# Will this change to a Trainium2 kernel pass its check?

The kernel runs 3 model parts in a row (swinl, vae, smol135) on the 8 cores of one Trainium2 chip. It is written with Tile and Bass and kept as a source tree under src/, which a build step joins into one file. The check builds it, runs it in the instruction-level simulator with the race detector on, and compares the outputs with a reference. The source before the change passes.

## The change

~~~diff
--- a/src/schedule.py
+++ b/src/schedule.py
@@ -140,19 +140,20 @@
     total = {r: sum(s.get(r, 0) for s in sent) for r in range(v_config.IN)}
     return lambda: settle(k, cc, gone, total, [key_board.whole(), value_board.whole()])
 GAPS = dict(
-    projected=(2, 0),
+    projected=(0, 1),
     selected=(0, 0),
-    turned=(2, 0),
-    queued=(2, 0),
-    scored=(1, 0),
+    turned=(0, 2),
+    queued=(0, 0),
+    scored=(3, 0),
     raised=(1, 0),
     weighted=(0, 0),
-    valued=(0, 4),
-    sent=(4, 3),
-    summed=(4, 0),
-    added=(3, 0),
-    hidden=(1, 2),
-    parted=(6, 0),
+    valued=(2, 0),
+    mixed=(0, 4),
+    sent=(5, 0),
+    summed=(0, 0),
+    added=(1, 0),
+    hidden=(3, 0),
+    parted=(11, 0),
 )
 def smol(k, settle_positions):
     work = Filler({name: pieces for name, (pieces, _) in GAPS.items()})
@@ -160,7 +161,7 @@
     def gap(name):
         work.gap(name)
         if count := GAPS[name][1]:
-            consts.warm(k, k.ps("v_pTp").bitcast(F32), count)
+            consts.warm(k, k.ps("v_s1")[:], count)
     every = own.tray(k).whole()
     with block(k, [k.sb("m_mixes")[:], k.sb("m_parts")[:], every], 2 + len(own.SENDERS)) as cc:
         mixes_landed, parts_landed, *rows_landed = cc.sems
@@ -178,6 +179,7 @@
         m_attend.mix(k, cc, mixes_landed)
         k.step("m_mlp")
         m_qkv.tokens(k)
+        gap("mixed")
         gap("sent")
         k.nc.scalar.preload_act_table_set("silu_and_others")
         m_mlp.project(k, gap)
--- a/src/vae/own.py
+++ b/src/vae/own.py
@@ -31,7 +31,7 @@
     score = [each(lambda k, j, i=i: _products(k, i, j), range(2)) for i in range(2)]
     low, soft = each(_maximum, range(2)), each(_weights, range(2))
     scale, turned = each(_scale, range(2)), each(_turn, range(2))
-    out = [*score[0], *score[1], low[0], soft[0], low[1], soft[1], scale[0], turned[0], scale[1], turned[1]]
+    out = [*score[0], low[0], soft[0], *score[1], low[1], soft[1], scale[0], turned[0], scale[1], turned[1]]
     out += each(_sums, range(KT)) + each(_mix, range(KT))
     return out + each(_project, range(KT)) + each(_rows, range(2))
 def _halves(k, i):
~~~

## Review

The change alters the GAPS table, the tile that warm writes (v_pTp to v_s1), adds a gap after m_qkv.tokens, and reorders pieces in own.py. What does src/schedule.py do around these lines?

~~~text
$ cat -n src/schedule.py | sed -n '125,204p'
125	        tail.part(k, cc, parts_landed)
126	        own.fetch_keys(k, key_board)
127	        stream.behind(k.sb("v_part"))
128	        own.stage_values(k, value_board)
129	        keys.drain()
130	        own.queries(k)
131	        tail.base(k)
132	        busy(1)
133	        tail.combine(k, lambda: k.nc.vector.memset(gate, 0.0), busy)
134	        k.nc.gpsimd.memset(gate, 0.0)
135	        k.step("m_pre")
136	        sent.append(share(k, cc, value_board, values_landed, gone))
137	    own.fetch_values(k, value_board)
138	    s_store.store(k, rows)
139	    settle_rows()
140	    total = {r: sum(s.get(r, 0) for s in sent) for r in range(v_config.IN)}
141	    return lambda: settle(k, cc, gone, total, [key_board.whole(), value_board.whole()])
142	GAPS = dict(
143	    projected=(2, 0),
144	    selected=(0, 0),
145	    turned=(2, 0),
146	    queued=(2, 0),
147	    scored=(1, 0),
148	    raised=(1, 0),
149	    weighted=(0, 0),
150	    valued=(0, 4),
151	    sent=(4, 3),
152	    summed=(4, 0),
153	    added=(3, 0),
154	    hidden=(1, 2),
155	    parted=(6, 0),
156	)
157	def smol(k, settle_positions):
158	    work = Filler({name: pieces for name, (pieces, _) in GAPS.items()})
159	    work.add(*own.pieces(k))
160	    def gap(name):
161	        work.gap(name)
162	        if count := GAPS[name][1]:
163	            consts.warm(k, k.ps("v_pTp").bitcast(F32), count)
164	    every = own.tray(k).whole()
165	    with block(k, [k.sb("m_mixes")[:], k.sb("m_parts")[:], every], 2 + len(own.SENDERS)) as cc:
166	        mixes_landed, parts_landed, *rows_landed = cc.sems
167	        k.step("m_in")
168	        cache.pad_scores(k)
169	        m_qkv.run(k, gap)
170	        k.step("m_attn")
171	        m_attend.scores(k, gap)
172	        m_attend.turn_weights(k)
173	        m_attend.shares(k)
174	        gap("weighted")
175	        m_attend.values(k)
176	        gap("valued")
177	        m_attend.spread_shares(k)
178	        m_attend.mix(k, cc, mixes_landed)
179	        k.step("m_mlp")
180	        m_qkv.tokens(k)
181	        gap("sent")
182	        k.nc.scalar.preload_act_table_set("silu_and_others")
183	        m_mlp.project(k, gap)
184	        m_mlp.hidden(k, gap)
185	        m_mlp.down(k, cc, parts_landed)
186	        settle_positions()
187	        gap("parted")
188	        assert not work.pieces
189	        own.send(k, cc, rows_landed)
190	    own.store(k)
191	    m_mlp.finish(k)
192	def run(tc, ins, outs):
193	    arena = Arena(STEPS, all_buffers())
194	    with ExitStack() as stack:
195	        arena.open(tc, stack)
196	        s_qkv.blank_keys(tc.nc, arena.sbuf("s_k"))
197	        k = Kit(tc, ins, outs, arena)
198	        stream = Stream(k, ins["swinl_b_o"].rearrange("(a c) -> a c", a=1)[:, 0:32])
199	        with tc.manual_schedule():
200	            prepare(k, stream)
201	            swinl(k, stream)
202	            smol(k, vae(k, stream))
~~~

Alongside the schedule, the order of pieces is changed in src/vae/own.py. Which tiles do those pieces read and write, and how many pieces are there?

~~~text
$ cat -n src/vae/own.py | sed -n '1,80p'
1	from src.common.base import ALU, BF, FN
2	from src.common.exchange import Board, Tray, copies_at, post, to_root_apart
3	from src.common.products import accumulate, channels
4	from src.common.softmax import low, weights
5	from src.common.turns import turn, turn_tiles
6	from src.vae import qkv
7	from src.vae.config import CH, IN, KT, LAST, N, ROWS, TILE, TILES
8	from src.vae.plan import COLS
9	FULL = 512
10	def _keys(row):
11	    return row.rearrange("(p f) -> p f", p=128)
12	def _values(row):
13	    return row.rearrange("(i p c) -> p i c", i=2, p=TILE)
14	def boards(k):
15	    return Board(k, "keys", 128 * KT * N, IN, BF), Board(k, "values", N * CH, IN, BF)
16	def stage_keys(k, board):
17	    post(k, board, _keys, k.sb("v_k")[:].rearrange("p t n -> p (t n)"))
18	def stage_values(k, board):
19	    post(k, board, _values, k.sb("v_v")[:])
20	def fetch_keys(k, board):
21	    copies_at(k, range(IN), [(k.sb("v_ks")[:].rearrange("p r t n -> p r (t n)"), board.whole().rearrange("r (p f) -> p r f", p=128))])
22	def fetch_values(k, board):
23	    rows = board.whole().rearrange("r (n c) -> (r n) c", c=CH)[:ROWS].rearrange("(j p) c -> p j c", p=128)
24	    half = TILES // 2
25	    copies_at(k, range(IN), [(k.sb("v_vs")[:, part], rows[:, part]) for part in (slice(0, half), slice(half, TILES))])
26	def queries(k):
27	    for o in range(KT):
28	        qkv.own_queries(k, o, k.ps(f"v_vp{o % 2}")[:, :N])
29	def pieces(k):
30	    each = lambda work, items: [lambda x=x: work(k, x) for x in items]
31	    score = [each(lambda k, j, i=i: _products(k, i, j), range(2)) for i in range(2)]
32	    low, soft = each(_maximum, range(2)), each(_weights, range(2))
33	    scale, turned = each(_scale, range(2)), each(_turn, range(2))
34	    out = [*score[0], *score[1], low[0], soft[0], low[1], soft[1], scale[0], turned[0], scale[1], turned[1]]
35	    out += each(_sums, range(KT)) + each(_mix, range(KT))
36	    return out + each(_project, range(KT)) + each(_rows, range(2))
37	def _halves(k, i):
38	    rest = ROWS - FULL
39	    return k.ps("v_s2" if i else "v_s0")[:TILE], k.ps("v_s1")[:TILE, i * rest : (i + 1) * rest]
40	def _products(k, i, j):
41	    full = FULL // N
42	    cut = FULL - full * N
43	    parts = [(slice(0, full), slice(0, N)), (slice(full, full + 1), slice(0, cut))]
44	    if j:
45	        parts = [(slice(full, full + 1), slice(cut, N)), (slice(IN - 1, IN), slice(0, LAST))]
46	    at, out = 0, _halves(k, i)[j]
47	    for cores, rows in parts:
48	        keys = lambda t: k.sb("v_ks")[:, cores, t, rows]
49	        shape = keys(0).shape
50	        acc = out[:, at : at + shape[1] * shape[2]].rearrange("p (r f) -> p r f", f=shape[2])
51	        accumulate(k, acc, [(k.sb("v_q")[:, t, i * TILE : (i + 1) * TILE], keys(t)) for t in range(KT)])
52	        at += shape[1] * shape[2]
53	def _maximum(k, i):
54	    soft = k.sb("v_soft")[:, i]
55	    for j, part in enumerate(_halves(k, i)):
56	        low(k, soft[:, j : j + 1], part)
57	    k.nc.vector.tensor_tensor(out=soft[:, 0:1], in0=soft[:, 0:1], in1=soft[:, 1:2], op=ALU.min)
58	def _weights(k, i):
59	    p, soft = k.sb("v_p")[:, i], k.sb("v_soft")[:, i]
60	    for j, part in enumerate(_halves(k, i)):
61	        out = p[:, j * FULL : j * FULL + part.shape[1]]
62	        weights(k, out, part, soft[:, 0:1], soft[:, j + 1 : j + 2])
63	def _scale(k, i):
64	    nc, p, total = k.nc, k.sb("v_p")[:, i], k.sb("v_soft")[:, i, 1:3]
65	    nc.vector.tensor_add(out=total[:, 0:1], in0=total[:, 0:1], in1=total[:, 1:2])
66	    nc.vector.reciprocal(out=total[:, 0:1], in_=total[:, 0:1])
67	    nc.vector.tensor_scalar(out=p, in0=p, scalar1=total[:, 0:1], scalar2=None, op0=ALU.mult)
68	def _turn(k, i):
69	    acc = k.ps("v_pTp")[:, : TILES * TILE].rearrange("p (j q) -> p j q", q=TILE)
70	    turn_tiles(k, lambda j: acc[:, j, :], k.sb("v_p")[:, i])
71	    k.nc.vector.tensor_copy(out=k.sb("v_pT")[:, :, i * TILE : (i + 1) * TILE], in_=acc)
72	def _place(k, bank, part):
73	    return k.ps(f"v_s{bank % 3}")[:, part * N : (part + 1) * N]
74	def _sum(k, o):
75	    return _place(k, o, o // 3)
76	def _projected(k, o):
77	    return _place(k, o + 1, 2 - o // 3)
78	def _sums(k, o):
79	    vs, pT = k.sb("v_vs"), k.sb("v_pT")
80	    accumulate(k, _sum(k, o), [(vs[:, j, o * 128 : (o + 1) * 128], pT[:, j, :]) for j in range(TILES)])
~~~

Pieces keep second-half scores of both row tiles, sums and projections in v_s1 (own.py lines 39 and 73), and warm now writes v_s1. Hazards: warm overwriting live v_s1, banks placed over m_ tiles, wrong piece order, engine blocking. Where are warm, Filler and v_s1 defined?

~~~text
$ grep -rnE 'warm|Filler|v_s[012]|v_pTp|gap\(|[^_]gap\b|busy' src
src/swinl/proj.py:2:from src.common.consts import warm
src/swinl/proj.py:31:    busy = lambda count: warm(k, k.ps("s_warm2")[:], count)
src/swinl/proj.py:32:    busy(15)
src/swinl/proj.py:47:    busy(4)
src/swinl/norm.py:2:from src.common.consts import warm
src/swinl/norm.py:15:        warm(k, k.ps("s_warm")[:], 1)
src/swinl/norm.py:19:    warm(k, k.ps("s_warm")[:], 9)
src/swinl/plan.py:58:        ps("s_warm", [PARTS, 512], "s_begin", "s_norm", at=2),
src/swinl/plan.py:59:        ps("s_warm2", [PARTS, 512], "s_swap", "s_swap", at=6),
src/vae/norm.py:23:def coefficients(k, recv, gain, bias, busy, root=inv_sqrt):
src/vae/norm.py:29:    busy()
src/vae/norm.py:62:def first(k, busy):
src/vae/norm.py:64:    coefficients(k, recv[:, 1 : 1 + IN], "vae_g_r1", "vae_b_r1", busy)
src/vae/norm.py:73:def second(k, busy):
src/vae/norm.py:74:    coefficients(k, k.sb("v_recv2")[:, :IN], "vae_g_r2", "vae_b_r2", busy)
src/vae/norm.py:80:def third(k, busy):
src/vae/norm.py:82:    coefficients(k, k.sb("v_recv3")[:, :IN], "vae_g_at", "vae_b_at", busy, log_root)
src/vae/tail.py:32:def combine(k, arrived, busy):
src/vae/tail.py:45:    busy(6)
src/vae/tail.py:52:    busy(1)
src/vae/plan.py:22:        ps("v_warm", [PARTS, 512], "v_gn1", "v_tail"),
src/vae/plan.py:68:        ps("v_pTp", [PARTS, 1024], "m_attn", "m_mlp", BF, at=2),
src/vae/own.py:39:    return k.ps("v_s2" if i else "v_s0")[:TILE], k.ps("v_s1")[:TILE, i * rest : (i + 1) * rest]
src/vae/own.py:69:    acc = k.ps("v_pTp")[:, : TILES * TILE].rearrange("p (j q) -> p j q", q=TILE)
src/vae/own.py:89:    acc = (k.ps("v_pTp")[:TILE], k.ps("v_s0")[:TILE].bitcast(BF))[i][:, :CH]
src/schedule.py:7:from src.common.filler import Filler
src/schedule.py:43:    consts.warm(k, k.ps("s_warm")[:], 10)
src/schedule.py:78:    keys = Filler()
src/schedule.py:80:    def busy(count=7):
src/schedule.py:81:        consts.warm(k, k.ps("v_warm")[:], count)
src/schedule.py:95:    v_norm.first(k, busy)
src/schedule.py:104:    v_norm.second(k, busy)
src/schedule.py:119:        v_norm.third(k, busy)
src/schedule.py:132:        busy(1)
src/schedule.py:133:        tail.combine(k, lambda: k.nc.vector.memset(gate, 0.0), busy)
src/schedule.py:158:    work = Filler({name: pieces for name, (pieces, _) in GAPS.items()})
src/schedule.py:160:    def gap(name):
src/schedule.py:161:        work.gap(name)
src/schedule.py:163:            consts.warm(k, k.ps("v_pTp").bitcast(F32), count)
src/schedule.py:169:        m_qkv.run(k, gap)
(67 lines in all)
~~~

own.py places scores, sums and projections in v_s0 to v_s2, and plan.py line 68 puts v_pTp at bank 2 for m_attn to m_mlp. What are the banks and lives of the v_s tiles in src/vae/plan.py?

~~~text
$ cat -n src/vae/plan.py | sed -n '1,80p'
1	from src.common.arena import ps, sb
2	from src.common.base import BF, F32, PARTS
3	from src.common.stream import Load
4	from src.common.vectors import Columns
5	from src.vae.config import CH, HALO, IN, KT, N, ROWS, STATS, TAIL, TILE, TILES
6	VECTORS = ("g_r1", "b_r1", "g_r2", "b_r2", "g_at", "b_at", "b_q", "b_k", "b_v", "b_o")
7	COLS = Columns("v", [(f"vae_{n}", 128) for n in VECTORS], {f"vae_{n}": CH for n in VECTORS})
8	def norm_plan():
9	    tail = KT * TAIL
10	    return [
11	        sb("v_bn", [PARTS, KT, 2, 6], "v_gn1", "v_gn3", F32),
12	        sb("v_square", [PARTS, KT * 4], "v_gn1", "v_gn3", F32),
13	        sb("v_send1", [PARTS, STATS + 8], "v_gn1", "v_conv1", F32),
14	        sb("v_recv1", [PARTS, 10, STATS + 8], "s_begin", "v_conv1", F32),
15	        sb("v_send2", [PARTS, STATS], "v_conv1", "v_conv1", F32),
16	        sb("v_recv2", [PARTS, 8, STATS], "s_begin", "v_conv1", F32),
17	        sb("v_send3", [PARTS, STATS + tail], "v_conv2", "v_gn3", F32),
18	        sb("v_recv3", [PARTS, 8, STATS + tail], "s_begin", "v_tail", F32),
19	        sb("v_sum", [PARTS, 2 * KT], "v_gn1", "v_gn3", F32),
20	        sb("v_coef", [PARTS, 5, KT], "v_gn1", "v_gn3", F32),
21	        ps("v_mean", [PARTS, 2 * KT], "v_gn1", "v_gn3"),
22	        ps("v_warm", [PARTS, 512], "v_gn1", "v_tail"),
23	    ]
24	def conv_plan():
25	    return [
26	        sb("v_x", [PARTS, KT, N + 2 * HALO], "s_mlp", "v_conv2"),
27	        *[sb(f"v_h1_{t}", [PARTS, N + 4], "v_gn1", "v_conv1") for t in range(KT)],
28	        sb("v_brows1", [2, CH], "s_begin", "v_conv1"),
29	        sb("v_brows2", [1, CH], "s_begin", "v_conv2"),
30	        sb("v_y1", [PARTS, KT, N + 2], "v_conv1", "v_conv2", F32),
31	        *[sb(f"v_h2_{t}", [PARTS, N + 2], "v_conv1", "v_conv2") for t in range(KT)],
32	        sb("v_x3", [PARTS, KT, N], "v_conv2", "m_mlp", F32),
33	    ] + [ps(f"v_c{o}", [PARTS, 256], "v_conv1", "v_conv2") for o in range(KT)]
34	def tail_plan():
35	    return [
36	        sb("v_h3t", [PARTS, KT, TAIL], "v_gn3", "v_tail"),
37	        sb("v_qt", [PARTS, KT, TAIL], "v_gn3", "v_tail"),
38	        sb("v_xbt", [PARTS, KT, TAIL], "v_tail", "v_tail", F32),
39	        sb("v_bqs", [PARTS, KT], "v_gn1", "m_mlp", F32),
40	        sb("v_keymask", [1, N], "s_begin", "v_tail"),
41	        sb("v_pt", [TAIL, N], "v_tail", "v_tail"),
42	        sb("v_ptT", [TILE, 2, TAIL], "v_tail", "v_tail"),
43	        sb("v_part", [TAIL, CH // 2 + 2], "v_tail", "v_tail", F32),
44	        sb("v_parts", [TAIL, 8, CH // 2 + 2], "s_begin", "v_tail", F32),
45	        sb("v_share", [TAIL, 4, IN], "v_tail", "v_tail", F32),
46	        sb("v_diag", [TAIL, IN, TAIL], "v_tail", "v_tail"),
47	        sb("v_mixt", [PARTS, KT, TAIL], "v_tail", "v_tail"),
48	        sb("v_yt", [PARTS, KT, TAIL], "v_tail", "m_mlp"),
49	        ps("v_qtp", [PARTS, 3, KT, TAIL], "v_gn3", "v_tail"),
50	        ps("v_st", [TILE, 512], "v_tail", "v_tail"),
51	        ps("v_ot", [TAIL, CH], "v_tail", "v_tail"),
52	    ]
53	def own_plan():
54	    return [
55	        sb("v_q", [PARTS, KT, N], "v_tail", "m_mlp"),
56	        sb("v_k", [PARTS, KT, N], "v_gn3", "m_mlp"),
57	        sb("v_v", [TILE, 2, CH], "v_gn3", "m_mlp"),
58	        sb("v_ks", [PARTS, IN, KT, N], "v_gn1", "m_mlp"),
59	        sb("v_vs", [PARTS, TILES, CH], "v_conv1", "m_mlp"),
60	        sb("v_p", [TILE, 2, ROWS], "m_in", "m_mlp"),
61	        sb("v_soft", [TILE, 2, 3], "m_in", "m_mlp", F32),
62	        sb("v_pT", [PARTS, TILES, N], "m_in", "m_mlp"),
63	        sb("v_mixT", [PARTS, KT, N], "m_in", "m_mlp"),
64	        sb("v_yT", [PARTS, KT, N], "m_in", "m_mlp"),
65	        sb("v_all", [TILE, IN, 2, CH], "m_pre", "m_mlp"),
66	        sb("v_y", [TILE, 2, CH], "m_pre", "m_mlp"),
67	        *[ps(f"v_s{i}", [PARTS, 512], "m_in", "m_mlp", at=i + i // 2) for i in range(3)],
68	        ps("v_pTp", [PARTS, 1024], "m_attn", "m_mlp", BF, at=2),
69	    ]
70	def plan():
71	    out = COLS.plan("s_begin", "v_gn1", "m_mlp")
72	    out += [sb(f"v_wc{i}", [PARTS, 3, KT, CH], "s_mlp", f"v_conv{i}") for i in (1, 2)]
73	    out += [sb(f"v_w{n}", [PARTS, KT, CH], "s_mlp", dict(k="v_gn3", v="v_tail").get(n, "m_mlp")) for n in "qkvo"]
74	    out += [sb("v_h3", [PARTS, KT, N], "v_gn3", "m_mlp"), *[ps(f"v_kp{i}", [PARTS, 512], "v_gn3", "v_gn3") for i in range(2)], *[ps(f"v_vp{i}", [PARTS, CH], "v_tail", "v_tail") for i in range(2)]]
75	    return out + norm_plan() + conv_plan() + tail_plan() + own_plan()
76	def small_loads(k):
77	    rows = [[k.ins["vae_b_c1c"].rearrange("(a c) -> a c", a=1), k.ins["vae_time"][0:1, :]], [k.ins["vae_b_c2c"].rearrange("(a c) -> a c", a=1)]]
78	    out = [Load(f"v_brows{i}", [(k.sb(f"v_brows{i}")[j : j + 1], src) for j, src in enumerate(of)]) for i, of in enumerate(rows, 1)]
79	    return COLS.loads(k) + out
80	def _tall(src):
~~~

The import at schedule.py line 7 names src.common.filler. How does Filler hand out pieces at a gap, and what does it do with a name or piece count that does not match?

~~~text
$ cat -n src/common/filler.py | sed -n '1,50p'
1	class Filler:
2	    def __init__(self, gaps=None):
3	        self.pieces, self.gaps = [], dict(gaps or {})
4	    def add(self, *pieces):
5	        self.pieces += pieces
6	    def run(self, count):
7	        for _ in range(min(count, len(self.pieces))):
8	            self.pieces.pop(0)()
9	    def gap(self, name):
10	        self.run(self.gaps.pop(name))
11	    def drain(self):
12	        self.run(len(self.pieces))
~~~

The calls at schedule.py lines 43, 81 and 163 pass a PSUM region and a count to consts.warm. What does warm write, with which start flag and which operand, in src/common/consts.py?

~~~text
$ cat -n src/common/consts.py | sed -n '1,70p'
1	from concourse import bass
2	from src.common.arena import sb
3	from src.common.base import ALU, F32, PARTS
4	def plan(first, last):
5	    return [
6	        sb("eye", [PARTS, PARTS], first, last),
7	        sb("eye32", [PARTS, PARTS], first, last, F32),
8	        sb("minus_eye", [PARTS, PARTS], first, last),
9	        sb("ones", [PARTS, PARTS], first, last),
10	        sb("group_mean", [PARTS, PARTS], first, last, F32),
11	        sb("minus_half", [PARTS, 16], first, last, F32),
12	        sb("edge", [PARTS, 4], first, last, F32),
13	    ]
14	def band(nc, out, width, low, high, fill):
15	    n = out.shape[1]
16	    nc.gpsimd.affine_select(out=out, in_=out, pattern=[[-width, n]], compare_op=ALU.is_ge, fill=fill, base=-low, channel_multiplier=1)
17	    nc.gpsimd.affine_select(out=out, in_=out, pattern=[[width, n]], compare_op=ALU.is_ge, fill=fill, base=high, channel_multiplier=-1)
18	def build(k):
19	    nc = k.nc
20	    eye, eye32, ones = k.sb("eye"), k.sb("eye32"), k.sb("ones")
21	    nc.gpsimd.memset(ones[:], 1.0)
22	    nc.gpsimd.memset(k.sb("minus_half")[:], -0.5)
23	    nc.gpsimd.memset(eye32[:], 1.0)
24	    band(nc, eye32[:], 1, 0, 0, 0.0)
25	    nc.vector.tensor_copy(out=eye[:], in_=eye32[:])
26	    nc.vector.tensor_scalar(out=k.sb("minus_eye")[:], in0=eye[:], scalar1=-1.0, scalar2=None, op0=ALU.mult)
27	def build_group_mean(k, width, cores):
28	    nc, g = k.nc, k.sb("group_mean")
29	    groups = PARTS // width
30	    nc.gpsimd.memset(g[:], 1.0 / (width * cores))
31	    view = g[:].rearrange("p (g w) -> p g w", w=width)
32	    for pattern, base, mult in (([[-width, groups], [0, width]], 0, 1), ([[width, groups], [0, width]], width - 1, -1)):
33	        nc.gpsimd.affine_select(out=view, in_=view, pattern=pattern, compare_op=ALU.is_ge, fill=0.0, base=base, channel_multiplier=mult)
34	def build_edge(k, table):
35	    k.nc.sync.dma_start(out=k.sb("edge")[:], in_=table[bass.ds(k.pid, 1), :].to_broadcast([PARTS, table.shape[1]]))
36	def warm(k, acc, count):
37	    ones, (n, width) = k.sb("ones"), acc.shape
38	    wide = ones[:, 0:1].to_broadcast([PARTS, width])
39	    for _ in range(count):
40	        k.nc.tensor.matmul(acc, lhsT=ones[:, :n], rhs=wide, start=True, stop=True)
~~~

warm writes the given region with start and stop set, at consts.py line 40. Filler pops pieces in order. v_s1 lies at bank 1 and v_pTp at bank 2 (plan.py lines 67 and 68). Where does each gap name of GAPS occur among the m_ steps, and in what order?

~~~text
$ grep -rnE 'gap\(|after\(|gap[,)]' src/smol
src/smol/mlp.py:9:def project(k, gap):
src/smol/mlp.py:16:    gap("summed")
src/smol/mlp.py:22:    gap("added")
src/smol/mlp.py:25:def hidden(k, gap):
src/smol/mlp.py:34:    gap("hidden")
src/smol/attend.py:7:def scores(k, gap):
src/smol/attend.py:20:    gap("scored")
src/smol/attend.py:22:    gap("raised")
src/smol/qkv.py:8:def run(k, gap):
src/smol/qkv.py:28:    gap("projected")
src/smol/qkv.py:29:    own_tokens(k, qkv, gap)
src/smol/qkv.py:36:def own_tokens(k, qkv, gap):
src/smol/qkv.py:44:    gap("selected")
src/smol/qkv.py:51:    gap("turned")
src/smol/qkv.py:59:    gap("queued")
~~~

Which PSUM tiles are declared, with which steps and banks?

~~~text
$ grep -rnE '[^a-z_]ps\(f?"[a-z_{}0-9]+", ?\[' src
src/swinl/plan.py:58:        ps("s_warm", [PARTS, 512], "s_begin", "s_norm", at=2),
src/swinl/plan.py:59:        ps("s_warm2", [PARTS, 512], "s_swap", "s_swap", at=6),
src/swinl/plan.py:60:        *[ps(f"s_turn{i}", [PARTS, 3, WIN], "s_norm", "s_norm", BF, at=i) for i in range(2)],
src/swinl/plan.py:61:        *[ps(f"s_qk{i}", [CG, WIN], "s_qkv", "s_qkv") for i in range(3)],
src/swinl/plan.py:62:        ps("s_vp", [PARTS, CM], "s_qkv", "s_qkv"),
src/swinl/plan.py:63:        ps("s_mixp", [CG, WIN], "s_attn", "s_end", at=6),
src/swinl/plan.py:64:        ps("s_den", [PARTS, WIN], "s_qkv", "s_end", at=7),
src/swinl/plan.py:65:        *[ps(f"s_turn2{i}", [PARTS, KT // 2, OWN], "s_swap", "s_swap", BF, at=4 + i) for i in range(2)],
src/swinl/plan.py:66:        *[ps(f"s_down{i}", [PARTS, 512], "s_mlp", "v_gn1", at=i) for i in range(2)],
src/swinl/plan.py:67:        ps("s_yturn", [TILE, KT, PARTS], "v_gn1", "v_gn1", BF),
src/swinl/plan.py:69:    out += [ps(f"s_s{i}", [PARTS, WIN], "s_qkv", "s_attn", at=i) for i in range(3)]
src/swinl/plan.py:71:    out += [ps(f"s_up{i}", [PARTS, 512], "s_mlp", "s_mlp", at=at) for i, at in enumerate((6, 7, 4, 5))]
src/swinl/plan.py:73:    out += [ps("s_o0", [TILE, 2, 512], "s_last", "s_swap", at=0), ps("s_o1", [TILE, 2, 512], "s_end", "s_swap", at=2)]
src/vae/plan.py:21:        ps("v_mean", [PARTS, 2 * KT], "v_gn1", "v_gn3"),
src/vae/plan.py:22:        ps("v_warm", [PARTS, 512], "v_gn1", "v_tail"),
src/vae/plan.py:33:    ] + [ps(f"v_c{o}", [PARTS, 256], "v_conv1", "v_conv2") for o in range(KT)]
src/vae/plan.py:49:        ps("v_qtp", [PARTS, 3, KT, TAIL], "v_gn3", "v_tail"),
src/vae/plan.py:50:        ps("v_st", [TILE, 512], "v_tail", "v_tail"),
src/vae/plan.py:51:        ps("v_ot", [TAIL, CH], "v_tail", "v_tail"),
src/vae/plan.py:67:        *[ps(f"v_s{i}", [PARTS, 512], "m_in", "m_mlp", at=i + i // 2) for i in range(3)],
src/vae/plan.py:74:    out += [sb("v_h3", [PARTS, KT, N], "v_gn3", "m_mlp"), *[ps(f"v_kp{i}", [PARTS, 512], "v_gn3", "v_gn3") for i in range(2)], *[ps(f"v_vp{i}", [PARTS, CH], "v_tail", "v_tail") for i in range(2)]]
src/common/vectors.py:17:        ] + ([] if self.beside else [ps(f"{t}_turn", [PARTS, 2 * PARTS], turn, turn, BF)])
src/smol/plan.py:60:        *[ps(f"m_qkvp{i}", [PARTS, 512], "m_in", "m_in") for i in range(2)],
src/smol/plan.py:61:        ps("m_small", [PARTS, 512], "m_in", "m_in"),
src/smol/plan.py:62:        ps("m_s", [PARTS, 2, 512], "m_in", "m_attn", at=6),
src/smol/plan.py:64:        ps("m_few", [PARTS, 512], "m_attn", "m_attn"),
src/smol/plan.py:65:        ps("m_o", [64, 2, 512], "m_mlp", "m_mlp"),
src/smol/plan.py:66:        ps("m_turn2", [PARTS, 1024], "m_mlp", "m_mlp", BF),
src/smol/plan.py:67:        ps("m_mid2", [PARTS, 512], "m_mlp", "m_mlp"),
~~~

The KT, N, ROWS and TILE values decide the piece count and the columns of v_s1 that hold scores. What are they in src/vae/config.py?

~~~text
$ grep -rnE = src/vae/config.py
1:ROWS, CH, GROUPS = 768, 512, 32
2:EPS, SCALE = 1e-6, 0.044194174
3:N = 160
4:TILE = 80
5:TILES = ROWS // 128
6:IN = 5
7:LAST = ROWS - (IN - 1) * N
8:KT = CH // 128
9:TAIL = 16
10:HALO = 2
11:LOWEST = -3.0e38
12:STATS = 2 * KT * 4
13:PART = LAST // 2
14:EDGES = tuple((float(r > 0), float(r < IN - 1), (N - LAST) / LAST * (r < IN - 1), (r < IN - 1) / PART) for r in range(8))
~~~

own.py lines 56 and 62 call low and weights from src/common/softmax.py. How do they turn scores into weights, so that an overwritten score gives a finite or an infinite result?

~~~text
$ cat -n src/common/softmax.py | sed -n '1,40p'
1	from src.common.base import ALU, AX, FN
2	def low(k, out, scores):
3	    k.nc.vector.tensor_reduce(out=out, in_=scores, axis=AX.X, op=ALU.max, negate=True)
4	def weights(k, out, scores, minus_max, total):
5	    k.nc.scalar.activation(out=out, in_=scores, func=FN.Exp, bias=minus_max, accum_out=total)
6	def part_weights(k, out, minus_max, lowest):
7	    k.nc.scalar.activation(out=out, in_=minus_max, func=FN.Exp, bias=lowest, scale=-1.0)
~~~

The pieces call accumulate in src/common/products.py. Which start and stop flags does it set, and does it touch more of the bank than its own columns?

~~~text
$ grep -rnE . src/common/products.py
1:def accumulate(k, out, parts, start=True, stop=True, **flags):
2:    for i, (left, right) in enumerate(parts):
3:        first, last = start and i == 0, stop and i == len(parts) - 1
4:        done = k.nc.tensor.matmul(out, lhsT=left, rhs=right, start=first, stop=last, **flags)
5:    return done
6:def channels(w, o, h):
7:    return [(w[:, t, o * 128 : (o + 1) * 128], h[:, t, :]) for t in range(w.shape[1])]
8:def rows(h, which, w):
9:    return [(h[:, t, which], w[:, t, :]) for t in range(w.shape[1])]
10:def side_by_side(k, sums):
11:    for i in range(len(sums[0][1])):
12:        for out, parts in sums:
13:            left, right = parts[i]
14:            k.nc.tensor.matmul(out, lhsT=left, rhs=right, start=i == 0, stop=i == len(parts) - 1)
~~~

Tiles are taken from src.common.arena. How does the arena open and close tiles of a step, and which bank does at= give?

~~~text
$ cat -n src/common/arena.py | sed -n '1,80p'
1	from math import prod
2	from src.common.base import BF, F32, size_of
3	SBUF_BYTES = 204 * 1024
4	BANK_BYTES = 2048
5	BANKS = 8
6	class Buf:
7	    space, unit = "sbuf", 64
8	    def __init__(self, name, shape, dtype, first, last):
9	        self.name, self.shape, self.dtype, self.first, self.last = name, list(shape), dtype, first, last
10	        self.units = -(-prod(self.shape[1:]) * size_of(dtype) // self.unit)
11	class Bank(Buf):
12	    space, unit = "psum", BANK_BYTES
13	    def __init__(self, name, shape, dtype, first, last, at=None):
14	        super().__init__(name, shape, dtype, first, last)
15	        self.at = at
16	def first_fit(bufs, span, limit):
17	    placed = []
18	    hand = [b for b in bufs if getattr(b, "at", None) is not None]
19	    rest = sorted((b for b in bufs if b not in hand), key=lambda b: -b.units * (1 + span(b)[1] - span(b)[0]))
20	    start = {}
21	    for b in hand + rest:
22	        lo, hi = span(b)
23	        busy = sorted((s, s + n) for s, n, l, h in placed if l <= hi and lo <= h)
24	        at = getattr(b, "at", None)
25	        if at is None:
26	            at = 0
27	            for s, e in busy:
28	                if s - at >= b.units:
29	                    break
30	                at = max(at, e)
31	        assert at + b.units <= limit, f"{b.name}: no room ({at + b.units} of {limit} units)"
32	        placed.append((at, b.units, lo, hi))
33	        start[b.name] = at
34	    return start
35	class Arena:
36	    def __init__(self, steps, bufs):
37	        self.order, self.now = {s: i for i, s in enumerate(steps)}, 0
38	        span = self.span
39	        self.bufs = {b.name: b for b in bufs}
40	        assert len(self.bufs) == len(bufs), [b.name for b in bufs if self.bufs[b.name] is not b]
41	        sb = [b for b in bufs if b.space == "sbuf"]
42	        self.start = first_fit(sb, span, SBUF_BYTES // Buf.unit)
43	        self.start |= first_fit([b for b in bufs if b.space == "psum"], span, BANKS)
44	        self.high = max(self.start[b.name] + b.units for b in sb) * Buf.unit
45	        self.tiles, self.pools = {}, {}
46	    def span(self, b):
47	        return self.order[b.first], self.order[b.last]
48	    def step(self, name):
49	        assert self.order[name] >= self.now, name
50	        self.now = self.order[name]
51	    def open(self, tc, stack):
52	        self.pools["sbuf"] = stack.enter_context(tc.sbuf_pool(name="arena", bufs=1))
53	        self.pools["psum"] = stack.enter_context(tc.psum_pool(name="banks", bufs=1))
54	    def _tile(self, name, space):
55	        b = self.bufs[name]
56	        first, last = self.span(b)
57	        assert b.space == space and first <= self.now <= last, f"{name} in step {list(self.order)[self.now]}"
58	        if name not in self.tiles:
59	            at = self.start[name] * b.unit
60	            self.tiles[name] = self.pools[space].tile(b.shape, b.dtype, name=name, offset=at)
61	        return self.tiles[name]
62	    def sbuf(self, name):
63	        return self._tile(name, "sbuf")
64	    def psum(self, name):
65	        return self._tile(name, "psum")
66	def sb(name, shape, first, last, dtype=BF):
67	    return Buf(name, shape, dtype, first, last)
68	def ps(name, shape, first, last, dtype=F32, at=None):
69	    return Bank(name, shape, dtype, first, last, at)
~~~

The tolerance stays unseen. The deciding fact is read: four warms write all of v_s1 between the row tile 1 products and _maximum for row tile 1.

## Verdict

1. The change moves pieces, reorders score and softmax pieces in own.py, and sends warm to v_s1 instead of v_pTp. KT is 4, so there are 26 pieces; the new counts 3+1+2+5+1+3+11 also give 26, and the assert at schedule.py line 188 holds.
2. Before, the four warms at valued wrote v_pTp ahead of both _turn pieces; the three at sent and the two at hidden came after both, when _turn had copied its result to v_pT, and _rows writes v_pTp anew (own.py line 89).
3. Now scored runs both products of row tile 0 and its maximum, raised its weights, valued both products of row tile 1. The mixed gap then runs four warms, and only the sent gap runs _maximum and _weights of row tile 1.
4. own.py line 39 keeps row tile 1's second part in v_s1 columns 256 to 511. consts.py lines 36 to 40 write all 512 columns with start set: a product of ones over 128 partitions, so 128 each. The scores are lost.
5. The warms at projected and turned precede every piece, so they harm nothing. Banks: v_s0 to v_s2 lie at 0, 1, 3 and v_pTp at 2 through their lives; first_fit places tiles without at= around them, and m_s, the other fixed tile of the m_ steps, starts at bank 6.
6. Race and cycle: products and warms are both tensor engine matmuls in order, and the later reads likely wait for the warms. The send follows the parted gap as before; a cycle is unlikely, though Tile's lowering was not read.
7. softmax.py subtracts the maximum, so weights stay finite: 256 keys get weight likely near 1, the others near 0. The rows of row tile 1 come out wrong; the tolerance is unseen, but the error is likely large.

Forecast: wrong values.

## The check

~~~text
tile_stack_swinl_vae_smol135.py: 38 modules, 1884 lines
Relative error of output 0 in the simulator: 4.282e-03
Relative error of output 1 in the simulator: 1.062e-01
Relative error of output 2 in the simulator: 5.682e-03
E   AssertionError: relative error 1.061700e-01 > 2e-2 in output 1
E   assert 0.1061700209508611 < 0.02
1 failed
~~~

## Finding the cause

The check reported wrong values: output 1 alone fails, at 1.0617e-01 against 2e-2, as the overwritten row tile 1 scores would give. Does warming v_s0, whose scores are already used at the mixed gap, bring output 1 back under the limit?

The message names output 1, the VAE output, with relative error 0.1062 over 0.02; outputs 0 and 2 are within it. With the new counts, the valued gap runs the two products of row tile 1, whose last 256 scores go to v_s1 columns 256 to 511 (own.py line 39). The mixed gap then runs four warms on k.ps("v_s1")[:], and consts.py line 40 writes 128 over all 512 columns. _maximum and _weights of row tile 1 run only in the sent gap and read those 128s, so the softmax of that tile likely puts its weight on the last 256 keys. What set it off is the change of the warm target to v_s1 together with mixed=(0, 4) between valued and sent.

~~~diff
--- a/src/schedule.py
+++ b/src/schedule.py
@@ -161,7 +161,7 @@
     def gap(name):
         work.gap(name)
         if count := GAPS[name][1]:
-            consts.warm(k, k.ps("v_s1")[:], count)
+            consts.warm(k, k.ps("v_s0")[:], count)
     every = own.tray(k).whole()
     with block(k, [k.sb("m_mixes")[:], k.sb("m_parts")[:], every], 2 + len(own.SENDERS)) as cc:
         mixes_landed, parts_landed, *rows_landed = cc.sems
~~~

The check passes. v_s0 holds nothing at projected and turned; at mixed its row tile 0 scores were already read by _maximum and _weights in scored and raised, and _sums writes it anew later. The reorder, counts and warms of the change stay, and output 1 likely falls under 2e-2.

~~~text
tile_stack_swinl_vae_smol135.py: 38 modules, 1884 lines
Relative error of output 0 in the simulator: 4.282e-03
Relative error of output 1 in the simulator: 4.728e-03
Relative error of output 2 in the simulator: 5.682e-03
1 passed
~~~

## Why

In src/schedule.py the changed gap function pointed consts.warm at all 512 columns of v_s1, and the new mixed gap ran four such matmuls. The valued gap had put the last 256 scores of each row of row tile 1 in v_s1 columns 256 to 511 (src/vae/own.py, _halves), while _maximum and _weights for that tile came only in the sent gap, so they read the warm product, 128, instead. The run failed on output 1, at 0.1062 against 0.02. Changing only the warm target to v_s0 brought it to 0.0047, and the check passed. Carry away: this kernel failed when warm overwrote scores between their products and their softmax, and held, before the change and in the passing version, when warm wrote a tile whose contents at that point no later piece needed.

Read before the verdict: src/schedule.py:125-204, src/vae/own.py:1-80, src/vae/plan.py:1-80, src/common/filler.py:1-50, src/common/consts.py:1-70, src/common/softmax.py:1-40, src/common/arena.py:1-80.
